# Will this change to a Trainium2 kernel pass its check?

The kernel runs 3 model parts in a row (gemma1b, dsv2, olmo1) on the 8 cores of one Trainium2 chip. It is written with Tile and Bass and kept as a source tree under src/, which a build step joins into one file. The check builds it, runs it in the instruction-level simulator with the race detector on, and compares the outputs with a reference. The source before the change passes.

## The change

~~~diff
--- a/src/common/stream.py
+++ b/src/common/stream.py
@@ -1,36 +1,35 @@
 class Stream:
-    DEPTH = 8
+    DEPTH, WINDOW, PIECE = 8, 4, 2048
     def __init__(self, tc):
-        self.tc, self.turn = tc, 0
+        self.tc, self.turn, self.flow = tc, 0, 0
         self.sems = [tc.alloc_semaphore(f"stream{i}") for i in range(self.DEPTH)]
+        self.flows = [tc.alloc_semaphore(f"flow{i}") for i in range(self.WINDOW)]
         self.left, self.ticks, self.need = tc.alloc_semaphore("left"), 0, 0
-    def sent(self, lanes, pause=()):
-        with lanes.section("sent", list(pause[:1])) as s:
+    def sent(self, lanes):
+        with lanes.section("sent", []) as s:
             s.pool.up(self.tc.nc.gpsimd.nop())
-            for t in pause:
-                self.tc.nc.gpsimd.wait_ge(s.pool.sem, s.pool.n)
-                s.pool.up(self.tc.nc.gpsimd.memset(t[:], 0.0))
             self.tc.nc.gpsimd.nop().then_inc(self.left, 1)
         self.ticks += 1
     def gate(self):
         self.need = self.ticks
-    def batch(self, *loads, queue=None):
-        queue = queue or self.tc.nc.sync
-        sem = self.sems[self.turn % self.DEPTH]
-        loads = list(loads)
+    def _issue(self, name, sem, queue, loads):
         tensors = list({id(load[0]): load[0] for load in loads}.values())
-        with self.tc.tile_critical(name=f"load{self.turn}", done={(sem, 16 * len(loads)): [t[:] for t in tensors]}):
+        with self.tc.tile_critical(name=name, done={(sem, 16 * len(loads)): [t[:] for t in tensors]}):
             if self.need:
                 queue.wait_ge(self.left, self.need)
                 self.need = 0
             for tensor, source, *dst in loads:
                 queue.dma_start(dst[0] if dst else tensor[:], source).then_inc(sem, 16)
+    def batch(self, *loads, queue=None):
+        self._issue(f"load{self.turn}", self.sems[self.turn % self.DEPTH], queue or self.tc.nc.sync, list(loads))
         self.turn += 1
     def run(self, batches):
         for loads in batches:
-            self.batch(*loads)
-def pieces(tensor, source, cuts, dst=None):
-    dst = tensor[:] if dst is None else dst
-    edges = [0, *cuts, source.shape[1]]
-    return [(tensor, source[:, a:z, :], dst[:, a:z, :]) for a, z in zip(edges, edges[1:])]
+            for tensor, source, *dst in loads:
+                dst = dst[0] if dst else tensor[:]
+                step = source.shape[1] if len(source.shape) < 3 else max(1, self.PIECE // (2 * source.shape[2]))
+                for at in range(0, source.shape[1], step):
+                    piece = slice(at, min(at + step, source.shape[1]))
+                    self._issue(f"flow{self.flow}", self.flows[self.flow % self.WINDOW], self.tc.nc.sync, [(tensor, source[:, piece], dst[:, piece])])
+                    self.flow += 1
 
--- a/src/dsv2/layer.py
+++ b/src/dsv2/layer.py
@@ -1,12 +1,9 @@
 from src.common.consts import ACT, ALU, gain
-from src.common.stream import pieces
 from src.dsv2.config import GEMMA_TILES as G, TILES
 def rows(env, name):
     return env.ins["dsv2_" + name].rearrange("(k p) n -> p k n", p=128)
 def attention_loads(env, m):
-    loads = {name: (w, rows(env, name)) for w, name in ((m.wkv, "w_kv"), (m.wq, "w_q"), (m.lift, "w_lift"))}
-    loads["w_o"] = pieces(m.wo, rows(env, "w_o"), (1,))
-    return loads
+    return {name: (w, rows(env, name)) for w, name in ((m.wkv, "w_kv"), (m.wq, "w_q"), (m.lift, "w_lift"), (m.wo, "w_o"))}
 def _fold(nc, s, m, c, w, k, freed, parts):
     g = lambda k: gain(c, "dsv2_g_a")[:, k : k + 1]
     if k + G < TILES:
--- a/src/dsv2/plan.py
+++ b/src/dsv2/plan.py
@@ -1,8 +1,8 @@
 from src.common.arena import BF16, CONST, F32, WEIGHT as W, WORK as A
 TABLE = {
-    "wkv": (W + 69312, [128, 16, 576], BF16),
-    "wq": (W + 87744, [128, 16, 384], BF16),
-    "wqr": (W + 100032, [128, 9, 128], BF16),
+    "wkv": (W + 69504, [128, 16, 576], BF16),
+    "wq": (W + 87936, [128, 16, 384], BF16),
+    "wqr": (W + 100224, [128, 9, 128], BF16),
     "lift": (W + 104128, [128, 4, 512], BF16),
     "wo": (W + 108224, [128, 2, 2048], BF16),
     "gate0": (W + 116480, [128, 5568], BF16),
--- a/src/gemma1b/plan.py
+++ b/src/gemma1b/plan.py
@@ -5,11 +5,11 @@
     "wv": (W + 4608, [128, 9, 256], BF16),
     "wq": (W + 9216, [128, 9, 256], BF16),
     "wo": (W + 13824, [128, 2, 1152], BF16),
-    "gate": (W + 22080, [128, 9, 864], BF16),
-    "up0": (W + 37632, [128, 4, 864], BF16),
-    "up1": (W + 44544, [128, 5, 864], BF16),
-    "down0": (W + 53184, [128, 7, 640], BF16),
-    "down1": (W + 62144, [128, 7, 512], BF16),
+    "gate": (W + 22272, [128, 9, 864], BF16),
+    "up0": (W + 37824, [128, 4, 864], BF16),
+    "up1": (W + 44736, [128, 5, 864], BF16),
+    "down0": (W + 53376, [128, 7, 640], BF16),
+    "down1": (W + 62336, [128, 7, 512], BF16),
     "xo": (A, [128, 1152], BF16),
     "xt": (A + 2304, [128, 9, 48], F32),
     "sq": (A + 4032, [128, 9, 48], BF16),
@@ -30,7 +30,6 @@
     "qsq": (A + 18240, [128, 2, 192], BF16),
     "rq": (A + 19008, [128, 2], F32),
     "rs2": (A + 19072, [128, 48], F32),
-    "pause": (W + 79744, [128, 1024], BF16),
     "qt": (A + 19776, [128, 2, 192], BF16),
     "sm": (A + 20544, [128, 2, 384], F32),
     "p": (A + 23616, [128, 2, 384], BF16),
--- a/src/schedule.py
+++ b/src/schedule.py
@@ -66,46 +66,36 @@
         r.gather(0, g.kvo[:])
         stream.sent(env.lanes)
         stream.gate()
-        lifts = g_layer.lift_loads(env, g)
-        stream.run(([wo], [lifts[0]], [lifts[1]]))
+        stream.run(([wo], *([load] for load in g_layer.lift_loads(env, g))))
         setup.fill_queries(nc, env.lanes, env.arena, env.c, t)
         setup.mask(nc, env.lanes, env.c, t)
         g_queries.run(env, g)
+        more, lowers = d_layer.attention_loads(env, d), g_layer.lower_loads(env, g)
+        stream.run(([more["w_kv"]], *lowers, [more["w_q"]]))
         g_entry.residual(env, g)
         g_scores.run(env, g)
         setup.load_rest(nc, env.ins, env.c, t)
         g_mix.run(env, g)
         r.scatter(1, g.yhead0[:])
         r.scatter(2, g.yhead1[:])
-        stream.sent(env.lanes)
-        stream.gate()
-        stream.batch(lifts[2])
+        d_ffn.prepare(env, d.gate0, d.gate1, d.up0, d.up1)
+        stream.run(([more["w_lift"]], [more["w_o"]], *([load] for load in d_layer.lift_loads(env, d))))
         g_attn_out.run(env, g)
         r.gather(3, g.h20[:])
         r.gather(4, g.h21[:])
-        stream.sent(env.lanes, [g.pause])
         r.gather(5, g.h2c[:])
         setup.fill_rest(nc, env.lanes, env.arena, env.c, t)
 def gemma_ffn(env, g, d):
-    stream = env.stream
-    stream.gate()
-    down0, down1 = g_layer.lower_loads(env, g)
-    more = d_layer.attention_loads(env, d)
-    stream.run(([more["w_kv"]], down0, down1, [more["w_q"]], [more["w_lift"]], more["w_o"]))
-    d_ffn.prepare(env, d.gate0, d.gate1, d.up0)
     d_keys.prepare(env, d)
     keys = d_layer.fold_kv(env, d, lambda i: range(3 * i - 12, 3 * i - 9) if i >= 4 else ())
     queries = d_layer.fold_q(env, d, lambda i: (i - 2,) if 2 <= i < 8 else range(6, 9) if i == 8 else ())
     g_ffn.first(env, g, keys, queries)
 def dsv2_attention(env, d, g, o):
     nc, tc, stream = env.nc, env.tc, env.stream
-    lifts = d_layer.lift_loads(env, d)
+    more = o_layer.loads(env, o)
     with Round(tc, [g.sumsa0[:], g.sumsa1[:], d.yall0[:], d.yall1[:], d.latall[:]]) as r:
         r.scatter(0, g.parta0[:])
         r.scatter(1, g.parta1[:])
-        stream.sent(env.lanes)
-        stream.gate()
-        stream.batch(lifts[0])
         g_ffn.lift_piece(env, g, 0, 4)
         nc.scalar.preload_act_table_set(LOG_EXP)
         g_fold.run(env, g, False, d.y0a)
@@ -113,25 +103,23 @@
         r.gather(3, d.y0a[:, FOLDED:, :])
         d_latent.run(env, d)
         r.gather(4, d.lat[:])
-        stream.sent(env.lanes, [g.pause])
-        stream.gate()
-        stream.run([load] for load in lifts[1:3])
         nc.scalar.preload_act_table_set(GELU)
         g_ffn.lift_piece(env, g, 4, 7, banks=(3, 4, 6))
-        d_ffn.prepare(env, d.up1)
         d_ffn.prepare_lower(env, d)
-        stream.batch(lifts[3])
+        stream.run(d_layer.lower_loads(env, d))
         nc.scalar.preload_act_table_set(LOG_EXP)
         d_queries.squares(env, d)
         d_queries.products(env, d, 0)
         d_queries.products(env, d, 1)
+        stream.run([load] for load in more["k"])
         d_queries.turn(env, d)
         d_keys.rotary(env, d)
         d_keys.run(env, d)
     env.nc.gpsimd.tensor_copy(env.c.y0t[:, :, :OWN], d.y0a[:])
     d_scores.run(env, d)
+    stream.run((more["qkv"][:1], more["qkv"][2:]))
 def dsv2_out(env, d, g, o):
-    stream = env.stream
+    stream, more = env.stream, o_layer.loads(env, o)
     with Round(env.tc, [d.sumsx[:], d.sums0[:], d.sums1[:], d.hall2a[:], d.hall2b0[:], d.hall2b1[:], g.sumsb[:]]) as r:
         d_mix.start(env, d)
         r.scatter(0, d.partx[:])
@@ -139,23 +127,19 @@
         r.scatter(1, d.part0[:])
         d_mix.products(env, d, 1)
         r.scatter(2, d.part1[:])
+        stream.run((more["qkv"][1:2],))
         g_ffn.lower_piece(env, g, 0, 4)
         d_attn_out.run(env, d, False)
         r.gather(3, d.h2a[:])
         g_ffn.lower_piece(env, g, 4, 9)
         r.scatter(6, g.partb[:])
+        stream.run((more["v"],))
         d_attn_out.run(env, d, True)
         r.gather(4, d.h2b0[:])
         r.gather(5, d.h2b1[:])
-        stream.sent(env.lanes, [g.pause, g.pause, g.pause])
         env.nc.scalar.preload_act_table_set(SILU)
         d_ffn.lift(env, d)
 def dsv2_ffn(env, d, g, o):
-    stream = env.stream
-    stream.gate()
-    stream.run(d_layer.lower_loads(env, d))
-    more = o_layer.loads(env, o)
-    stream.run((more["k"][:2], more["k"][2:]))
     env.nc.scalar.preload_act_table_set(LOG_EXP)
     g_fold.start(env, g, True)
     d_ffn.pack_more(env, d)
@@ -170,13 +154,10 @@
     into = [d.sumsa[:], o.hall[:], o.mixall[:], d.sumsb0[:], d.sumsb1[:], o.res[:], y0[:], y1[0][:], y1[1][:], o.rows[:]]
     with Round(tc, into) as r:
         r.scatter(0, d.parta[:])
-        env.stream.sent(env.lanes)
-        env.stream.gate()
-        more = o_layer.loads(env, o)
-        env.stream.run((more["qkv"][:1], more["qkv"][1:]))
         g_output.own(env, g, y0)
         r.to_rank0(6, g.nat[:48, :], g_output.place(y0))
         d_ffn.lift_piece(env, d, 3, 6)
+        env.stream.run((o_layer.loads(env, o)["wo"],))
         nc.scalar.preload_act_table_set(LOG_EXP)
         d_fold.first(env, d)
         o_cache.run(env, o, 0)
@@ -185,9 +166,6 @@
         o_entry.finish(env, o)
         r.gather(1, o.h[:])
         r.scatter(5, d.y1t[:, :, 0:6].rearrange("p (s n) t -> p s n t", s=8))
-        env.stream.sent(env.lanes)
-        env.stream.gate()
-        env.stream.run((more["v"], more["wo"]))
         o_scores.prepare(env, o)
         o_cache.run(env, o, 2)
         o_cache.run(env, o, 3)
~~~

## Review

The diff moves wkv, wq, wqr, gate, up and down tiles by 192 bytes and removes the tile pause. This look at src/dsv2/plan.py, named in the diff, asks where each moved tile ends and what lies behind it.

~~~text
$ cat -n src/dsv2/plan.py | sed -n '1,80p'
1	from src.common.arena import BF16, CONST, F32, WEIGHT as W, WORK as A
2	TABLE = {
3	    "wkv": (W + 69312, [128, 16, 576], BF16),
4	    "wq": (W + 87744, [128, 16, 384], BF16),
5	    "wqr": (W + 100032, [128, 9, 128], BF16),
6	    "lift": (W + 104128, [128, 4, 512], BF16),
7	    "wo": (W + 108224, [128, 2, 2048], BF16),
8	    "gate0": (W + 116480, [128, 5568], BF16),
9	    "gate1": (W + 127616, [128, 5568], BF16),
10	    "up0": (W, [128, 5568], BF16),
11	    "up1": (W + 11136, [128, 5568], BF16),
12	    "down0": (W + 22272, [128, 6, 1024], BF16),
13	    "down1": (W + 34560, [128, 6, 1024], BF16),
14	    "wkr": (A + 25152, [128, 9, 128], BF16),
15	    "wtmp": (A + 39712, [128, 2, 576], F32),
16	    "y0a": (CONST + 5536, [128, 9, 32], BF16),
17	    "yall0": (W + 138752, [128, 8, 5, 32], BF16),
18	    "yall1": (W + 141312, [128, 8, 4, 32], BF16),
19	    "sqall": (W + 143360, [128, 9, 256], BF16),
20	    "rsq": (A + 53952, [128, 2], F32),
21	    "xga": (A + 13280, [128, 16, 6], F32),
22	    "xgb": (A + 13664, [128, 16, 26], F32),
23	    "sq": (A + 15328, [128, 9, 32], BF16),
24	    "sqa": (A + 15328, [128, 16, 6], BF16),
25	    "sqb": (A + 15520, [128, 16, 26], BF16),
26	    "lv": (A + 13280, [128, 4, 256], BF16),
27	    "rs": (A + 17376, [128, 32], F32),
28	    "lat": (A + 17504, [128, 5, 32], BF16),
29	    "latg": (A + 17824, [128, 4, 32], F32),
30	    "lsq": (A + 18336, [128, 4, 32], BF16),
31	    "lrs": (A + 18592, [128, 32], F32),
32	    "mixa": (A + 18720, [128, 2, 48], BF16),
33	    "mixb": (A + 18912, [128, 2, 208], BF16),
34	    "latall": (A + 29920, [128, 8, 5, 32], BF16),
35	    "q": (A + 32480, [128, 3, 256], BF16),
36	    "kn": (A + 34016, [128, 2, 256], BF16),
37	    "kr": (A + 16352, [128, 2, 256], BF16),
38	    "v": (A + 36064, [128, 2, 256], BF16),
39	    "t": (A + 47008, [128, 2, 256], F32),
40	    "kt": (A + 20736, [128, 2, 256], F32),
41	    "sm": (W + 146944, [128, 4, 256], F32),
42	    "st": (A + 53888, [128, 16], F32),
43	    "p": (W + 138752, [128, 4, 256], BF16),
44	    "inv": (W + 140800, [128, 2, 256], F32),
45	    "pt": (W + 144896, [128, 2, 2, 256], BF16),
46	    "partx": (A + 37088, [128, 8, 16, 6], BF16),
47	    "part0": (A + 38624, [128, 8, 8, 26], BF16),
48	    "part1": (A + 41952, [128, 8, 8, 26], BF16),
49	    "sumsx": (A + 22848, [128, 8, 16, 6], BF16),
50	    "sums0": (A + 24384, [128, 8, 8, 26], BF16),
51	    "sums1": (A + 27712, [128, 8, 8, 26], BF16),
52	    "x1": (A + 32480, [128, 16, 32], F32),
53	    "h2a": (A + 16352, [128, 16, 6], BF16),
54	    "h2b0": (A + 16544, [128, 8, 26], BF16),
55	    "h2b1": (A + 16960, [128, 8, 26], BF16),
56	    "hall2a": (A + 3328, [128, 8, 16, 6], BF16),
57	    "hall2b0": (A + 4864, [128, 8, 8, 26], BF16),
58	    "hall2b1": (A + 8192, [128, 8, 8, 26], BF16),
59	    "ha": (A + 17504, [128, 16, 48], BF16),
60	    "hb0": (A + 37088, [128, 8, 208], BF16),
61	    "hb1": (A + 40416, [128, 8, 208], BF16),
62	    "act": (A + 34560, [128, 3, 208], F32),
63	    "hida": (A + 19744, [128, 6, 48], BF16),
64	    "hidb": (A, [128, 6, 208], BF16),
65	    "parta": (A + 23232, [128, 8, 16, 6], BF16),
66	    "sumsa": (A + 24768, [128, 8, 16, 6], BF16),
67	    "partb0": (A + 37920, [128, 8, 8, 26], BF16),
68	    "partb1": (A + 41248, [128, 8, 8, 26], BF16),
69	    "sumsb0": (A + 44576, [128, 8, 8, 26], BF16),
70	    "sumsb1": (A + 47904, [128, 8, 8, 26], BF16),
71	    "y1t": (A + 51232, [128, 16, 32], BF16),
72	    "nat0": (A + 23232, [128, 1024], BF16),
73	    "nat1": (A + 20736, [128, 1024], BF16),
74	}
~~~

Answer: wqr at its new place ends at 100224 + 9*128*2 = 102528, below lift at 104128, and up1 of dsv2 covers W+11136 to W+22272. This look at the Gemma table from the diff asks which tiles share up1's bytes and where pause lay.

~~~text
$ cat -n src/gemma1b/plan.py | sed -n '1,70p'
1	from src.common.arena import BF16, CONST, F32, WEIGHT as W, WORK as A
2	TABLE = {
3	    "wk0": (W, [128, 4, 256], BF16),
4	    "wk1": (W + 2048, [128, 5, 256], BF16),
5	    "wv": (W + 4608, [128, 9, 256], BF16),
6	    "wq": (W + 9216, [128, 9, 256], BF16),
7	    "wo": (W + 13824, [128, 2, 1152], BF16),
8	    "gate": (W + 22080, [128, 9, 864], BF16),
9	    "up0": (W + 37632, [128, 4, 864], BF16),
10	    "up1": (W + 44544, [128, 5, 864], BF16),
11	    "down0": (W + 53184, [128, 7, 640], BF16),
12	    "down1": (W + 62144, [128, 7, 512], BF16),
13	    "xo": (A, [128, 1152], BF16),
14	    "xt": (A + 2304, [128, 9, 48], F32),
15	    "sq": (A + 4032, [128, 9, 48], BF16),
16	    "xg": (A + 4896, [128, 9, 48], F32),
17	    "rs": (A + 49600, [128, 48], F32),
18	    "kprod": (A + 6624, [128, 4, 48], F32),
19	    "ksq": (A + 7392, [128, 2, 48], BF16),
20	    "krs": (A + 7584, [128, 48], F32),
21	    "kvo": (A + 7776, [128, 4, 48], BF16),
22	    "kvall": (A + 8160, [128, 8, 4, 48], BF16),
23	    "xgo": (A + 11232, [128, 9, 48], BF16),
24	    "xq": (W + 69312, [128, 2, 1152], BF16),
25	    "sqq": (W + 73920, [128, 9, 192], BF16),
26	    "xgq": (A + 20544, [128, 9, 192], BF16),
27	    "vt": (A + 47008, [128, 2, 384], BF16),
28	    "v": (A + 43168, [128, 3, 256], BF16),
29	    "qprod": (A + 15168, [128, 4, 192], F32),
30	    "qsq": (A + 18240, [128, 2, 192], BF16),
31	    "rq": (A + 19008, [128, 2], F32),
32	    "rs2": (A + 19072, [128, 48], F32),
33	    "pause": (W + 79744, [128, 1024], BF16),
34	    "qt": (A + 19776, [128, 2, 192], BF16),
35	    "sm": (A + 20544, [128, 2, 384], F32),
36	    "p": (A + 23616, [128, 2, 384], BF16),
37	    "inv": (A + 25152, [128, 192], F32),
38	    "qraw": (A + 25920, [128, 2, 192], F32),
39	    "kraw": (A + 27456, [128, 2, 48], F32),
40	    "pt": (A + 28224, [128, 3, 192], BF16),
41	    "st": (A + 29376, [128, 16], F32),
42	    "mix": (A + 29440, [128, 2, 192], BF16),
43	    "yhead0": (A + 15168, [128, 8, 5, 24], BF16),
44	    "yhead1": (A + 17088, [128, 8, 4, 24], BF16),
45	    "ysums0": (A + 49792, [128, 8, 5, 24], BF16),
46	    "ysums1": (A + 51712, [128, 8, 4, 24], BF16),
47	    "t": (A + 30208, [128, 9, 48], F32),
48	    "h20": (A + 31936, [128, 5, 32], BF16),
49	    "h21": (A + 32256, [128, 4, 32], BF16),
50	    "h2c": (A + 32512, [128, 9, 16], BF16),
51	    "x1": (A + 45280, [128, 9, 32], F32),
52	    "x1b": (CONST + 1920, [128, 9, 16], F32),
53	    "hall0": (A + 32800, [128, 8, 5, 32], BF16),
54	    "hall1": (A + 35360, [128, 8, 4, 32], BF16),
55	    "hallc": (A + 37408, [128, 8, 9, 16], BF16),
56	    "act": (A, [128, 3, 256], F32),
57	    "hida": (A + 3072, [128, 7, 256], BF16),
58	    "hidb": (A + 52096, [128, 7, 128], BF16),
59	    "parta0": (A + 6912, [128, 8, 5, 32], BF16),
60	    "parta1": (A + 9472, [128, 8, 4, 32], BF16),
61	    "partb": (A, [128, 8, 9, 16], BF16),
62	    "sumsa0": (A + 20544, [128, 8, 5, 32], BF16),
63	    "sumsa1": (A + 23104, [128, 8, 4, 32], BF16),
64	    "sumsb": (A + 49792, [128, 8, 9, 16], BF16),
65	    "fold": (A + 11520, [128, 9, 32], F32),
66	    "fsq": (A + 12672, [128, 9, 32], BF16),
67	    "nat": (A + 20736, [128, 1152], BF16),
68	}
~~~

The order of loads and readers decides the overlaps that the diff's new load places may open. This look at src/schedule.py, changed by the diff, asks which steps stand before and after the moved loads.

~~~text
$ cat -n src/schedule.py | sed -n '1,80p'
1	import src.dsv2.attn_out as d_attn_out
2	import src.dsv2.ffn as d_ffn
3	import src.dsv2.fold as d_fold
4	import src.dsv2.keys as d_keys
5	import src.dsv2.latent as d_latent
6	import src.dsv2.layer as d_layer
7	import src.dsv2.mix as d_mix
8	import src.dsv2.output as d_output
9	import src.dsv2.plan as d_plan
10	import src.dsv2.queries as d_queries
11	import src.dsv2.scores as d_scores
12	import src.gemma1b.attn_out as g_attn_out
13	import src.gemma1b.entry as g_entry
14	import src.gemma1b.ffn as g_ffn
15	import src.gemma1b.fold as g_fold
16	import src.gemma1b.keys as g_keys
17	import src.gemma1b.layer as g_layer
18	import src.gemma1b.mix as g_mix
19	import src.gemma1b.output as g_output
20	import src.gemma1b.plan as g_plan
21	import src.gemma1b.queries as g_queries
22	import src.gemma1b.scores as g_scores
23	import src.olmo1.cache as o_cache
24	import src.olmo1.entry as o_entry
25	import src.olmo1.layer as o_layer
26	import src.olmo1.mix as o_mix
27	import src.olmo1.output as o_output
28	import src.olmo1.plan as o_plan
29	import src.olmo1.scores as o_scores
30	import src.olmo1.token as o_token
31	from src.common import setup
32	from src.common.consts import GELU, LOG_EXP, SILU
33	from src.common.env import Env
34	from src.common.exchange import Round, on_rank0
35	from src.dsv2.config import FOLDED, OWN, SPLIT
36	def run(tc, ins, outs, stack):
37	    env = Env(tc, ins, stack)
38	    nc = env.nc
39	    g = env.arena.lay("gemma", g_plan.TABLE)
40	    d = env.arena.lay("dsv2", d_plan.TABLE)
41	    o = env.arena.lay("olmo", o_plan.TABLE)
42	    t = setup.place(nc, env.arena)
43	    with tc.manual_schedule():
44	        gemma_attention(env, g, d, t)
45	        gemma_ffn(env, g, d)
46	        dsv2_attention(env, d, g, o)
47	        dsv2_out(env, d, g, o)
48	        dsv2_ffn(env, d, g, o)
49	        tail(env, g, d, o, outs)
50	def gemma_attention(env, g, d, t):
51	    nc, tc, stream = env.nc, env.tc, env.stream
52	    wk0, wk1, wq, wv, wo = g_layer.attention_loads(env, g)
53	    nc.scalar.preload_act_table_set(LOG_EXP)
54	    pid = nc.sync.partition_id()
55	    norm, *gains = setup.first_gains(env.ins, t)
56	    for loads in ([norm], [wk0], [wk1], gains):
57	        stream.batch(*loads, queue=nc.scalar)
58	    rows = g_entry.own_rows(env.ins, g, pid), g_entry.query_rows(env.ins, g, pid)
59	    stream.run(([rows[0]], setup.own_angles(env.ins, t, pid), [wv], [rows[1]], [wq], setup.query_angles(env.ins, env.c, t, pid)))
60	    setup.identity(nc, env.lanes, env.c, t)
61	    with Round(tc, [g.kvall[:], g.ysums0[:], g.ysums1[:], g.hall0[:], g.hall1[:], g.hallc[:]]) as r:
62	        g_entry.own(env, g, t)
63	        setup.fill_gains(nc, env.lanes, env.arena, env.c, t)
64	        setup.fill_own(nc, env.lanes, env.arena, env.c, t)
65	        g_keys.run(env, g, t)
66	        r.gather(0, g.kvo[:])
67	        stream.sent(env.lanes)
68	        stream.gate()
69	        lifts = g_layer.lift_loads(env, g)
70	        stream.run(([wo], [lifts[0]], [lifts[1]]))
71	        setup.fill_queries(nc, env.lanes, env.arena, env.c, t)
72	        setup.mask(nc, env.lanes, env.c, t)
73	        g_queries.run(env, g)
74	        g_entry.residual(env, g)
75	        g_scores.run(env, g)
76	        setup.load_rest(nc, env.ins, env.c, t)
77	        g_mix.run(env, g)
78	        r.scatter(1, g.yhead0[:])
79	        r.scatter(2, g.yhead1[:])
80	        stream.sent(env.lanes)
~~~

Answer: up1 of dsv2 shares bytes with Gemma wq (W+9216) and wo (W+13824); wkv at W+69504 shares bytes with xq (W+69312 to W+73920) and sqq. Open hazards: a load ahead of the last reader of xq, wo or sqq; shared flow semaphores; a sync queue that blocks behind a wait; lost gates; tiles placed elsewhere in W. This look at g_entry, named in schedule.py lines 58 to 74, asks whether residual reads xq.

~~~text
$ cat -n src/gemma1b/entry.py | sed -n '1,70p'
1	from concourse import bass
2	from src.common import norms
3	from src.common.arena import half
4	from src.common.consts import ALU, EPS
5	from src.gemma1b.config import OWN, ROWS, TILES
6	def own_rows(ins, m, pid):
7	    return m.xo, ins["gemma1b_x"].rearrange("(j c) d -> c j d", c=8)[bass.ds(pid, 1), :, :].rearrange("o j d -> (o j) d"), m.xo[:OWN, :]
8	def query_rows(ins, m, pid):
9	    mine = ins["gemma1b_x"].rearrange("(s g p) d -> s p g d", s=2, p=ROWS)[bass.ds(pid % 2, 1), :, :, :]
10	    return m.xq, mine.rearrange("o p g d -> (o p) g d"), m.xq[:ROWS, :, :]
11	def _turned(nc, s, bank, rows, tokens, ident):
12	    spread = rows.rearrange("t (p k) -> t k p", k=TILES)
13	    for k in range(TILES):
14	        last = nc.tensor.transpose(half(bank)[:, tokens * k : tokens * k + tokens], spread[:, k, :], ident)
15	    return s.pe.up(last), half(bank)[:, : tokens * TILES].rearrange("p (n t) -> p n t", n=TILES)
16	def own(env, m, t):
17	    nc, c, b = env.nc, env.c, env.banks
18	    with env.lanes.section("gemma.own", [m.xo, m.xgo, m.sq, t.norm, t.norm32, c.ident, c.ones, c.eps, b[6]]) as s:
19	        dve = s.dve
20	        nc.vector.memset(c.ones[:], 1.0)
21	        for i, value in enumerate(EPS):
22	            nc.vector.memset(c.eps[:, i : i + 1], value)
23	        full, x = _turned(nc, s, b[6], m.xo[:OWN, :], OWN, c.ident[:OWN, :OWN])
24	        got = dve.up(nc.vector.tensor_scalar(t.norm32[:], t.norm[:], 1.0, None, ALU.add))
25	        nc.vector.wait_ge(dve.sem, got)
26	        nc.vector.wait_ge(s.pe.sem, full)
27	        xg = dve.up(nc.vector.tensor_tensor(m.xgo[:], x, norms.over_tokens(t.norm32[:], OWN), ALU.mult))
28	        nc.scalar.wait_ge(dve.sem, xg)
29	        s.act.up(norms.squares(nc, m.sq[:], x))
30	        s.free(dve, xg, m.xgo, t.norm32)
31	def query_uses(env, m, t):
32	    return [m.xq, m.xgq, m.sqq, t.norm32, env.c.ident, env.banks[4], env.banks[5]]
33	def turn_queries(env, s, m):
34	    return [_turned(env.nc, s, env.banks[4 + g], m.xq[:ROWS, g, :], ROWS, env.c.ident[:ROWS, :ROWS]) for g in range(2)]
35	def leave_queries(env, s, m, t, g, turned):
36	    nc, (full, x) = env.nc, turned[g]
37	    at = slice(ROWS * g, ROWS * g + ROWS)
38	    nc.vector.wait_ge(s.pe.sem, full)
39	    xg = s.dve.up(nc.vector.tensor_tensor(m.xgq[:, :, at], x, norms.over_tokens(t.norm32[:], ROWS), ALU.mult))
40	    nc.scalar.wait_ge(s.dve.sem, xg)
41	    s.act.up(norms.squares(nc, m.sqq[:, :, at], x))
42	    if g:
43	        s.free(s.dve, xg, m.xgq)
44	def residual(env, m):
45	    nc, c, b = env.nc, env.c, env.banks
46	    with env.lanes.section("gemma.residual", [m.xo, m.xt, c.ident, b[7]]) as s:
47	        for k in range(TILES):
48	            last = nc.tensor.transpose(half(b[7])[:, 48 * k : 48 * k + 48], m.xo[:OWN, 128 * k : 128 * k + 128], c.ident[:OWN, :OWN])
49	        own = s.pe.up(last)
50	        nc.vector.wait_ge(s.pe.sem, own)
51	        s.dve.up(nc.vector.tensor_copy(m.xt[:].rearrange("p n t -> p (n t)"), half(b[7])[:, 0:432]))
~~~

Answer: residual reads xo at lines 46 to 48 and not xq; xq and sqq stand in the list that query_uses returns at line 32. This grep asks where else src/common places tiles in WEIGHT or CONST regions, where pause is used, and where first_gains and place stand.

~~~text
$ grep -rnE 'WEIGHT|\(W( \+ [0-9]+)?,|CONST|\bpause\b|\.pieces|pieces\(|gemma_weight|def (prepare|lay|section|place|free|lift_loads|lower_loads|loads|first_gains|load_rest)\b|[^a-z]W \+' src/common
src/common/arena.py:4:CONST, WORK, WEIGHT, END = 0, 7616, 61696, 212800
src/common/arena.py:12:    def lay(self, prefix, table):
src/common/stream.py:7:    def sent(self, lanes, pause=()):
src/common/stream.py:8:        with lanes.section("sent", list(pause[:1])) as s:
src/common/stream.py:10:            for t in pause:
src/common/stream.py:32:def pieces(tensor, source, cuts, dst=None):
src/common/order.py:68:    def free(self, line, count, *tensors):
src/common/order.py:109:    def section(self, name, uses):
src/common/setup.py:3:from src.common.arena import BF16, F32, WEIGHT, half
src/common/setup.py:7:AT = WEIGHT + 138752
src/common/setup.py:23:def place(nc, arena):
src/common/setup.py:34:def first_gains(ins, t):
src/common/setup.py:48:def load_rest(nc, ins, c, t):
src/common/consts.py:3:from src.common.arena import BF16, CONST, F32
src/common/consts.py:15:    "ident": (CONST, [128, 128], BF16),
src/common/consts.py:16:    "ones": (CONST + 256, [128, 128], BF16),
src/common/consts.py:17:    "ident32": (CONST + 512, [128, 128], F32),
src/common/consts.py:18:    "turn32": (CONST + 1024, [128, 128], BF16),
src/common/consts.py:19:    "turn64": (CONST + 1280, [128, 128], BF16),
src/common/consts.py:20:    "gain": (CONST + 1536, [128, ROWS], F32),
src/common/consts.py:21:    "mask1": (CONST + 1920, [128, 2, 384], BF16),
src/common/consts.py:22:    "mask2": (CONST + 3456, [128, 2, 256], BF16),
src/common/consts.py:23:    "cos2": (CONST + 4480, [128, 256], BF16),
src/common/consts.py:24:    "sin2": (CONST + 4992, [128, 256], BF16),
src/common/consts.py:25:    "pos": (CONST + 5504, [128, 6], F32),
src/common/consts.py:26:    "eps": (CONST + 7424, [128, 6], F32),
src/common/consts.py:27:    "ones32": (CONST + 7456, [128, 1], F32),
src/common/consts.py:28:    "weights2": (CONST + 7488, [128, 2], BF16),
src/common/consts.py:29:    "cs1": (CONST + 5536, [128, 2, 48], BF16),
src/common/consts.py:30:    "csq": (CONST + 5728, [128, 2, 192], BF16),
src/common/consts.py:31:    "y0t": (CONST + 6528, [128, 9, 48], BF16),
~~~

Answer: src/common/setup.py places tiles from W+138752 on, past gate1's end at W+138752; the grep covered only src/common. The free and section methods stand in src/common/order.py lines 68 and 109. This look asks how a section takes and gives back its tiles.

~~~text
$ cat -n src/common/order.py | sed -n '50,129p'
50	        ins.then_inc(self.sem, 1)
51	        self.n += 1
52	        at = self.order.get(ins.ins.name, -1)
53	        self.last |= {name: self.n for i, name in self.open if i <= at}
54	        self.open = [(i, name) for i, name in self.open if i > at]
55	        self.marks.append({**self.known, self: self.n})
56	        return self.n
57	class Section:
58	    def __init__(self, tc, engines, name, sems, uses):
59	        self.tc, self.engines, self.name, self.uses, self.done = tc, engines, name, list(uses), {}
60	        self.lines = {e: Line(self, sems[e]) for e in ENGINES}
61	        self.early = set()
62	    def __enter__(self):
63	        self.pe, self.act, self.dve, self.pool = self.lines.values()
64	        self.ctx = self.tc.tile_critical(name=self.name, done=self.done)
65	        self.ctx.__enter__()
66	        self.engines.section = self
67	        return self
68	    def free(self, line, count, *tensors):
69	        self.done.setdefault((line.sem, count), []).extend(t[:] for t in tensors)
70	        self.early |= {id(t) for t in tensors}
71	    def release(self, *tensors):
72	        for line in self.lines.values():
73	            if line.n:
74	                self.free(line, line.n, *tensors)
75	    def warm(self):
76	        self.pool.up(self.tc.nc.gpsimd.nop())
77	    def tick(self, line):
78	        engine = getattr(self.engines, next(ENGINES[e] for e in ENGINES if self.lines[e] is line))
79	        engine.wait_ge(line.sem, line.n)
80	        line.up(engine.nop())
81	    def _users(self, name):
82	        users = [(line, line.last[name]) for line in self.lines.values() if name in line.last]
83	        users = users or [(line, line.n) for line in self.lines.values() if line.n]
84	        for line, n in users:
85	            if all(line.marks[n].get(other, 0) >= m for other, m in users):
86	                return [(line, n)]
87	        return users
88	    def __exit__(self, *exc):
89	        self.engines.section = None
90	        if exc[0] is None:
91	            for name in ENGINES.values():
92	                getattr(self.engines, name).flush()
93	            named = set(self.done)
94	            for t in self.uses:
95	                for line, n in self._users(t[:].tensor.name) if id(t) not in self.early else ():
96	                    while (line.sem, n) in named and n < line.n:
97	                        n += 1
98	                    self.done.setdefault((line.sem, n), []).append(t[:])
99	            for line in self.lines.values():
100	                assert not line.open, (self.name, line.open)
101	                if line.n:
102	                    self.done.setdefault((line.sem, line.n), [])
103	        return self.ctx.__exit__(*exc)
104	class Lanes:
105	    RING = 4
106	    def __init__(self, tc, engines):
107	        self.tc, self.engines, self.turn = tc, engines, 0
108	        self.sets = [{e: tc.alloc_semaphore(f"lane_{e}{i}") for e in ENGINES} for i in range(self.RING)]
109	    def section(self, name, uses):
110	        sems = self.sets[self.turn % self.RING]
111	        self.turn += 1
112	        return Section(self.tc, self.engines, name, sems, uses)
~~~

Answer: order.py lines 94 to 98 put each used tile that was not freed early on completion counts of a section, and lines 104 to 112 reuse 4 sets of semaphores, and hold no wait_ge for overlaps or reuse. This grep asks where lib defines tile_critical, manual_schedule and alloc_semaphore.

~~~text
$ grep -rnE 'def (tile_critical|manual_schedule|alloc_semaphore)|done *sem|done=|overlap' lib/concourse
(library or docs, not printed)
~~~

Answer: lib/concourse/tile_rust.pyi lines 667, 734 and 849 hold the three definitions. The diff loads up1 of dsv2 (W+11136 to W+22272) ahead of g_attn_out.run, and moves some of the olmo loads up into dsv2_attention. This grep asks who reads wo, wkv, wq, wqr and lift, and which olmo tiles lie in W.

~~~text
$ grep -rnE '\bm\.(wo|wkv|wqr?|wqr|lift)\b|^    "(k|wk|wq|wv|wo|qkv|v|kc|vc|k[0-9]|v[0-9]|w[a-z0-9]*|cache[a-z0-9]*)": \(W.*(32|16), |olmo.*\(W' src
src/olmo1/layer.py:9:        "qkv": [(m.wq, rows("w_q")), (m.wk, rows("w_k")), (m.wv, rows("w_v"))],
src/olmo1/plan.py:5:    "wq": (W + 96000, [128, 16, 256], BF16),
src/olmo1/plan.py:6:    "wk": (W + 104192, [128, 16, 256], BF16),
src/olmo1/plan.py:7:    "wv": (W + 138752, [128, 16, 256], BF16),
src/olmo1/token.py:5:    uses = [m.hall, m.wq, m.wk, m.wv, m.qk, m.turned, m.qr, m.vt, m.prod, c.turn64, c.gain, *b[:3]]
src/olmo1/token.py:8:        for i, w in enumerate((m.wq, m.wk, m.wv)):
src/gemma1b/mix.py:5:    with env.lanes.section("gemma.mix", [m.v, m.pt, m.mix, m.wo, m.yhead0, m.yhead1, *b[:2], *b[3:8]]) as s:
src/gemma1b/mix.py:16:            lambda n, k: m.wo[:, k, 128 * n : 128 * n + 128],
src/gemma1b/queries.py:6:    uses = [m.xgq, m.sqq, m.wq, m.qprod, m.qraw, m.qsq, m.qt, m.rq, c.ones, c.gain, c.eps, c.csq, b[6], b[1], b[3]]
src/gemma1b/queries.py:12:                last = nc.tensor.matmul(bank[:, :Q], m.wq[:, k, 128 * part : 128 * part + 128], m.xgq[:, k, :], start=k == 0, stop=k == TILES - 1)
src/gemma1b/layer.py:7:    return (m.wk0, k[:, :EARLY, :]), (m.wk1, k[:, EARLY:, :]), (m.wq, runs("w_q")), (m.wv, runs("w_v")), (m.wo, rows(env, "w_o"))
src/gemma1b/plan.py:6:    "wq": (W + 9216, [128, 9, 256], BF16),
src/dsv2/latent.py:7:    uses = [m.y0a, m.sq, m.rs, m.wkv, m.wkr, m.lat, m.latg, m.lsq, m.lrs, c.ones, c.gain, c.eps, b[5], b[6], b[7]]
src/dsv2/latent.py:14:                w = m.wkv[:, k, 128 * n : 128 * n + 128] if n < L else m.wkr[:, k, :]
src/dsv2/mix.py:5:    uses = [m.mixa, m.mixb, m.wo, m.partx, b[0], b[1], b[2], b[3]]
src/dsv2/mix.py:20:                    last = nc.tensor.matmul(bank[:, 48 * j : 48 * j + 48], m.wo[:, k, at : at + 128], m.mixa[:, k, :], start=k == 0, stop=k == 1)
src/dsv2/mix.py:35:    with env.lanes.section("dsv2.products", [m.mixb, m.wo, part, *banks]) as s:
src/dsv2/mix.py:39:            lambda n, k: m.wo[:, k, 128 * n : 128 * n + 128],
src/dsv2/queries.py:8:    with env.lanes.section("dsv2.queries", [y, m.wq, m.wqr, *b[:3]]) as s:
src/dsv2/queries.py:12:                w = m.wqr[:, k, :] if n == 2 else m.wq[:, k, 192 * n : 192 * n + 128]
src/dsv2/layer.py:7:    loads = {name: (w, rows(env, name)) for w, name in ((m.wkv, "w_kv"), (m.wq, "w_q"), (m.lift, "w_lift"))}
src/dsv2/layer.py:8:    loads["w_o"] = pieces(m.wo, rows(env, "w_o"), (1,))
src/dsv2/layer.py:28:            _fold(env.nc, s, m, env.c, m.wkv, k, freed, [(m.wkv[:, k, :512], lambda ap: ap[:, :512]), rotary])
src/dsv2/layer.py:29:    return (m.wkv, m.wkr, m.wtmp, env.c.gain), work
src/dsv2/layer.py:35:            rotary = heads(m.wqr[:, k, :]), lambda ap: heads(ap)[:, :, 128:192]
src/dsv2/layer.py:36:            _fold(env.nc, s, m, env.c, m.wq, k, freed, [(heads(m.wq[:, k, :])[:, :, :128], lambda ap: heads(ap)[:, :, :128]), rotary])
src/dsv2/layer.py:37:    return (m.wq, m.wqr, m.wtmp, env.c.gain), work
src/dsv2/plan.py:3:    "wkv": (W + 69312, [128, 16, 576], BF16),
src/dsv2/plan.py:4:    "wq": (W + 87744, [128, 16, 384], BF16),
src/dsv2/plan.py:5:    "wqr": (W + 100032, [128, 9, 128], BF16),
src/dsv2/keys.py:23:    with env.lanes.section("dsv2.keys", [m.latall, m.lv, m.lift, m.kn, m.v, *b]) as s:
src/dsv2/keys.py:27:                last = nc.tensor.matmul(b[h][:, :256], m.lift[:, k, 256 * h : 256 * h + 128], m.latall[:, :, k, :], start=k == 0, stop=k == L - 1)
src/dsv2/keys.py:33:                w = m.lift[:, k, :].rearrange("p (h e) -> p h e", h=2)[:, :, 128:256]
~~~

Answer: Gemma wo is read at src/gemma1b/mix.py 16, ahead of the moved up1 load; lift is read at src/dsv2/keys.py 27 and 33; olmo wk at W+104192 shares bytes with dsv2 wo. The regexp missed the cache tiles. This look at src/olmo1/plan.py asks where k and v lie, since the diff loads k ahead of d_keys.run.

~~~text
$ cat -n src/olmo1/plan.py | sed -n '1,50p'
1	from src.common.arena import BF16, F32, WEIGHT as W, WORK as A
2	TABLE = {
3	    **{f"k{i}": (W + 71424 + 6144 * i, [128, 24, 128], BF16) for i in range(4)},
4	    "v": (W + 46848, [128, 96, 128], BF16),
5	    "wq": (W + 96000, [128, 16, 256], BF16),
6	    "wk": (W + 104192, [128, 16, 256], BF16),
7	    "wv": (W + 138752, [128, 16, 256], BF16),
8	    "wo0": (W + 112384, [128, 8, 256], BF16),
9	    "wo1": (W + 146944, [128, 8, 256], BF16),
10	    "mean": (A + 3264, [128, 6], F32),
11	    "cen": (A + 2496, [128, 16, 6], F32),
12	    "cg": (A + 2880, [128, 16, 6], F32),
13	    "sq": (A + 20320, [128, 16, 6], BF16),
14	    "rs": (A + 20704, [128, 8], F32),
15	    "h": (A + 20512, [128, 16, 6], BF16),
16	    "hall": (A + 13280, [128, 8, 16, 6], BF16),
17	    "qk": (A + 14816, [128, 192], BF16),
18	    "turned": (A + 15200, [128, 192], F32),
19	    "qr": (A + 15968, [128, 192], BF16),
20	    "vt": (A + 16352, [128, 96], F32),
21	    "prod": (A + 16736, [128, 96], F32),
22	    "s": (A + 17120, [128, 96], F32),
23	    "st": (A + 17504, [128, 16], F32),
24	    "p": (A + 17568, [128, 128], BF16),
25	    "inv": (A + 17824, [128, 96], F32),
26	    "ps": (A + 11520, [128, 128], BF16),
27	    "pt": (A + 11776, [128, 2, 96], BF16),
28	    "new": (A + 18528, [128, 128], F32),
29	    "t": (A + 19040, [128, 96], F32),
30	    "mix": (A + 19424, [128, 2, 48], BF16),
31	    "mixall": (A + 52256, [128, 8, 2, 48], BF16),
32	    "res": (A + 30400, [128, 8, 2, 6], BF16),
33	    "yt": (A + 30592, [128, 96], BF16),
34	    "rows": (A + 7424, [128, 1792], BF16),
35	    "y": (A + 31296, [128, 256], BF16),
36	}
~~~

Answer: k0 to k3 lie at W+71424 to W+96000, over dsv2 wkv and wq but below lift, and latent.py 14 and queries.py 12, which read wkv and wq, stand ahead in order; v spans W+46848 to W+71424. The diff's run cuts axis 1 of source and destination alike. This grep asks which sources and destinations the load lists give and where prepare writes.

~~~text
$ grep -rnE 'ins\[|env\.ins|\brows\(|runs\(|def (_?lift|_?lower|prepare|loads|.*angles)|memset\(|_loads\(env, m\)|split\(|m\.(gate|up|down)[01]?\b' src
src/olmo1/layer.py:2:def loads(env, m):
src/olmo1/layer.py:3:    rows = lambda name: env.ins["olmo1_" + name].rearrange("(k p) n -> p k n", p=128)
src/olmo1/layer.py:4:    cache = lambda name: env.ins["olmo1_" + name].rearrange("b h (s j) e -> (h s) b (j e)", j=2)
src/olmo1/layer.py:6:    k, wo = cache("k_past"), rows("w_o")
src/olmo1/layer.py:9:        "qkv": [(m.wq, rows("w_q")), (m.wk, rows("w_k")), (m.wv, rows("w_v"))],
src/olmo1/scores.py:42:def prepare(env, m):
src/olmo1/scores.py:43:    env.nc.gpsimd.memset(m.pt[:], 0.0)
src/gemma1b/output.py:5:def rows(env, m):
src/gemma1b/output.py:8:        leave.rows(env.nc, s, (b[4], b[7]), c.ident, lambda k: c.y0t[:, k, :], OWN, TILES, m.nat)
src/gemma1b/layer.py:2:def rows(env, name):
src/gemma1b/layer.py:3:    return env.ins["gemma1b_" + name].rearrange("(k p) n -> p k n", p=128)
src/gemma1b/layer.py:4:def attention_loads(env, m):
src/gemma1b/layer.py:5:    runs = lambda name: env.ins["gemma1b_" + name].rearrange("(p k) n -> p k n", k=9)
src/gemma1b/layer.py:6:    k = runs("w_k")
src/gemma1b/layer.py:7:    return (m.wk0, k[:, :EARLY, :]), (m.wk1, k[:, EARLY:, :]), (m.wq, runs("w_q")), (m.wv, runs("w_v")), (m.wo, rows(env, "w_o"))
src/gemma1b/layer.py:8:def lift_loads(env, m):
src/gemma1b/layer.py:9:    up = rows(env, "w_up")
src/gemma1b/layer.py:10:    return (m.gate, rows(env, "w_gate")), (m.up0, up[:, :LATE, :]), (m.up1, up[:, LATE:, :])
src/gemma1b/layer.py:11:def lower_loads(env, m):
src/gemma1b/layer.py:15:    for t, columns in ((m.down0, slice(0, 128 * SPLIT)), (m.down1, slice(128 * SPLIT, WIDTH))):
src/gemma1b/layer.py:16:        down = env.ins["gemma1b_w_down"][:, columns]
src/gemma1b/ffn.py:7:def _lift(nc, s, m, banks, tiles, hid, moving, columns, split=0, between=None):
src/gemma1b/ffn.py:10:        lambda i, k: m.gate[:, k, AT[i] : AT[i] + ROWS[i]],
src/gemma1b/ffn.py:11:        lambda i, k: m.up0[:, k, AT[i] : AT[i] + ROWS[i]] if k < LATE else m.up1[:, k - LATE, AT[i] : AT[i] + ROWS[i]],
src/gemma1b/ffn.py:15:def _lower(nc, s, m, banks, outs, hid, out, ready, columns, halves=None, between=None):
src/gemma1b/ffn.py:16:    down = lambda n, k: m.down0[: ROWS[k], k, 128 * n : 128 * n + 128] if n < SPLIT else m.down1[: ROWS[k], k, 128 * (n - SPLIT) : 128 * (n - SPLIT) + 128]
src/gemma1b/ffn.py:24:    uses = [m.hall0, m.hall1, m.gate, m.up0, m.up1, m.down0, m.down1, m.act, m.hida, m.parta0, m.parta1, *b[:7]]
src/gemma1b/ffn.py:30:        s.release(m.hall0, m.hall1, m.gate, m.up0, m.up1, m.act, *b[:3])
src/gemma1b/ffn.py:33:def lift_piece(env, m, first, last, banks=(0, 1, 2)):
src/gemma1b/ffn.py:35:    with lanes.section("gemma.lift", [m.hallc, m.gate, m.up0, m.up1, m.act, m.hidb, *b[: min(3, last - first)]]) as s:
src/gemma1b/ffn.py:37:def lower_piece(env, m, first, last):
src/gemma1b/ffn.py:39:    with lanes.section("gemma.lower", [m.hidb, (m.down0, m.down1)[first // SPLIT], (m.down0, m.down1)[(last - 1) // SPLIT], m.partb, *b[3 : 3 + min(3, last - first)]]) as s:
src/gemma1b/heads.py:9:        raws.append(s.act.up(nc.scalar.activation(raw[:, i, :], bank, ACT.Copy, scale=gains[:, i : i + 1])))
src/gemma1b/entry.py:7:    return m.xo, ins["gemma1b_x"].rearrange("(j c) d -> c j d", c=8)[bass.ds(pid, 1), :, :].rearrange("o j d -> (o j) d"), m.xo[:OWN, :]
src/gemma1b/entry.py:9:    mine = ins["gemma1b_x"].rearrange("(s g p) d -> s p g d", s=2, p=ROWS)[bass.ds(pid % 2, 1), :, :, :]
src/gemma1b/entry.py:20:        nc.vector.memset(c.ones[:], 1.0)
src/gemma1b/entry.py:22:            nc.vector.memset(c.eps[:, i : i + 1], value)
src/schedule.py:55:    norm, *gains = setup.first_gains(env.ins, t)
src/schedule.py:58:    rows = g_entry.own_rows(env.ins, g, pid), g_entry.query_rows(env.ins, g, pid)
src/schedule.py:59:    stream.run(([rows[0]], setup.own_angles(env.ins, t, pid), [wv], [rows[1]], [wq], setup.query_angles(env.ins, env.c, t, pid)))
(110 lines in all)
~~~

Answer: gemma1b/ffn.py 24 to 39 hold the use lists of the sections that read gate, up and down, with lower_piece last on down, ahead of the v load; the 40 lines ended before src/dsv2, so its lists and prepare stay unseen. This look at src/dsv2/layer.py, changed by the diff, asks whether its lift and lower loads have destinations that an axis 1 cut matches, as gate0 is two-dimensional.

~~~text
$ cat -n src/dsv2/layer.py | sed -n '1,80p'
1	from src.common.consts import ACT, ALU, gain
2	from src.common.stream import pieces
3	from src.dsv2.config import GEMMA_TILES as G, TILES
4	def rows(env, name):
5	    return env.ins["dsv2_" + name].rearrange("(k p) n -> p k n", p=128)
6	def attention_loads(env, m):
7	    loads = {name: (w, rows(env, name)) for w, name in ((m.wkv, "w_kv"), (m.wq, "w_q"), (m.lift, "w_lift"))}
8	    loads["w_o"] = pieces(m.wo, rows(env, "w_o"), (1,))
9	    return loads
10	def _fold(nc, s, m, c, w, k, freed, parts):
11	    g = lambda k: gain(c, "dsv2_g_a")[:, k : k + 1]
12	    if k + G < TILES:
13	        term = m.wtmp[:, k % 2, : w.shape[2]]
14	        if k - 2 in freed:
15	            nc.scalar.wait_ge(s.dve.sem, freed[k - 2])
16	        nc.vector.wait_ge(s.act.sem, s.act.up(nc.scalar.activation(term, w[:, k + G, :], ACT.Copy, scale=g(k + G))))
17	    for to, columns in parts:
18	        if k + G < TILES:
19	            ins = nc.vector.scalar_tensor_tensor(to, columns(w[:, k, :]), g(k), columns(term), ALU.mult, ALU.add)
20	        else:
21	            ins = nc.vector.tensor_scalar(to, columns(w[:, k, :]), g(k), None, ALU.mult)
22	        freed[k] = s.dve.up(ins)
23	def fold_kv(env, m, tiles):
24	    freed = {}
25	    def work(s, i):
26	        for k in tiles(i):
27	            rotary = m.wkr[:, k, :].rearrange("p (r e) -> p r e", r=2), lambda ap: ap[:, 512:576].unsqueeze(1).to_broadcast([128, 2, 64])
28	            _fold(env.nc, s, m, env.c, m.wkv, k, freed, [(m.wkv[:, k, :512], lambda ap: ap[:, :512]), rotary])
29	    return (m.wkv, m.wkr, m.wtmp, env.c.gain), work
30	def fold_q(env, m, tiles):
31	    freed = {}
32	    heads = lambda ap: ap.rearrange("p (h e) -> p h e", h=2)
33	    def work(s, i):
34	        for k in tiles(i):
35	            rotary = heads(m.wqr[:, k, :]), lambda ap: heads(ap)[:, :, 128:192]
36	            _fold(env.nc, s, m, env.c, m.wq, k, freed, [(heads(m.wq[:, k, :])[:, :, :128], lambda ap: heads(ap)[:, :, :128]), rotary])
37	    return (m.wq, m.wqr, m.wtmp, env.c.gain), work
38	def lift_loads(env, m):
39	    out = []
40	    for name, tensors in (("w_gate", (m.gate0, m.gate1)), ("w_up", (m.up0, m.up1))):
41	        for i, t in enumerate(tensors):
42	            out.append((t, rows(env, name)[:, 8 * i : 8 * i + 8, :], t[:, : 8 * 684].rearrange("p (k n) -> p k n", k=8)))
43	    return out
44	def lower_loads(env, m):
45	    out = []
46	    for i, t in enumerate((m.down0, m.down1)):
47	        down = env.ins["dsv2_w_down"][:, 1024 * i : 1024 * i + 1024]
48	        out.append([(t, down[:640, :].rearrange("(k p) n -> p k n", p=128), t[:, :5, :]), (t, down[640:, :], t[:44, 5, :])])
49	    return out
~~~

Answer: src/dsv2/layer.py 42 and 48 pair source and destination axes, so axis 1 cuts match, and a two-dimensional row stays whole. Most open is the reuse of four flow semaphores. This look at lib/concourse/tile_rust.pyi, where the earlier grep put tile_critical at line 849, asks whether Tile waits before a done semaphore is reused and how it covers several writers of one tile.

~~~text
$ cat -n lib/concourse/tile_rust.pyi | sed -n '849,925p'
(library or docs, not printed)
~~~

Answer: lines 849 to 855 of tile_rust.pyi gave only the signature of tile_critical with its done map, so they do not show how a done semaphore is made ready for reuse or how several writers are covered. The byte layouts and most reader orders work out; semaphore reuse, the olmo wv overlap and prepare's engine stay open. Does the check pass the changed kernel?

## Verdict

1. The change cuts the loads given to stream.run into pieces on four flow semaphores, issues several of them earlier, drops several gates and pause, and moves tiles by 192 bytes.
2. Layout: dsv2 up1 ends at W+11136+11136 = 22272, formerly inside gate (22080), now at its start. Gemma down1 ends at 62336+7168 = 69504, where wkv starts; wqr ends at 102528, below lift at 104128.
3. up1 covers Gemma wo; mix.py 16 reads wo ahead of that load. residual (entry.py 46-48) reads xo, not xq; the section that lists sqq at queries.py 6 precedes the wkv load.
4. k0 to k3 share bytes with dsv2 wkv and wq; latent.py 14 and queries.py 12 stand ahead. The v load follows lower_piece(4, 9), reader of down. olmo wk follows the dsv2 wo products.
5. Cuts: layer.py 42 and 48 pair axis 1 of source and destination.
6. Open: olmo wv at W+138752 covers dsv2 p, inv and pt, whose readers were not opened; it is issued after d_scores.run, so likely ordered. The engine of d_ffn.prepare was not read.
7. Heaviest, open: flow semaphore reuse before earlier data is read. Old turns 11 (gate) and 19 (wo) shared a semaphore modulo 8, with gate read later in g_ffn.first, and passed. Tile likely orders reuse; this supports but does not close it. Likely result: passes.

Forecast: passes.

## The check

~~~text
tile_stack_gemma1b_dsv2_olmo1.py: 48 modules, 1953 lines
Relative error of output 0 in the simulator: 5.159e-03
Relative error of output 1 in the simulator: 6.776e-03
Relative error of output 2 in the simulator: 7.658e-03
1 passed
~~~

## What the pass rests on

The check passed, which leaves the reason open. The diff puts Gemma gate at W+22272, right behind dsv2 up1, whose preparation and load now precede the Gemma lift. This patch asks whether the 192-byte move of gate alone carries the earlier up1 fill: what does the check say when gate starts at W+22080 again?

The placement of Gemma gate at W+22272 keeps it clear of dsv2 up1, which spans W+11136 to W+22272. The lift loads fill gate first; d_ffn.prepare is now given up1 before the lift sections of src/gemma1b/ffn.py read gate. With gate at W+22080, the last 192 bytes of up1, behind the 8*684*2 = 10944 bytes of weights, lie on gate's first 192 bytes. The preparation likely writes them, so that the lift reads bytes last written through up1.

~~~diff
--- a/src/gemma1b/plan.py
+++ b/src/gemma1b/plan.py
@@ -5,7 +5,7 @@
     "wv": (W + 4608, [128, 9, 256], BF16),
     "wq": (W + 9216, [128, 9, 256], BF16),
     "wo": (W + 13824, [128, 2, 1152], BF16),
-    "gate": (W + 22272, [128, 9, 864], BF16),
+    "gate": (W + 22080, [128, 9, 864], BF16),
     "up0": (W + 37824, [128, 4, 864], BF16),
     "up1": (W + 44736, [128, 5, 864], BF16),
     "down0": (W + 53376, [128, 7, 640], BF16),
~~~

The build likely succeeds, and the simulator stops with a bad read: a PE matmul of the Gemma lift reads gate where up1 was written last, reported as potentially conflicting with up1.

~~~text
tile_stack_gemma1b_dsv2_olmo1.py: 48 modules, 1953 lines
E   concourse.bass_interp.WorkerFailure: Worker process crashed during simulation: 1 (exit code 1), 4 (exit code 1), 5 (exit code 1), 6 (exit code 1), 8 (exit code 1)
E   Worker 1 raised RuntimeError: Attempt to read data for sbuf tensor timed_kernel/gemma_gate_116 (id: 29) accessed memory that's potentially conflicting with
E     - timed_kernel/dsv2_up1_183 (debug: Some(OpDebugInfo(OpDebugInfoData { op_name: None, tensorizer_id: None, filename: Some("tile_stack_gemma1b_dsv2_olmo1.py"), lineno: Some(22), bass_funcname: Some("common_arena__Arena.lay"), kernel_name: Some("test_tile_stack_gemma1b_dsv2_olmo1:timed_kernel"), 
E    [len(self.mem_ids) = 207]
E   caused by RuntimeError: in instruction I-1259: OpDebugInfo(OpDebugInfoData { op_name: None, tensorizer_id: None, filename: Some("tile_stack_gemma1b_dsv2_olmo1.py"), lineno: Some(87), bass_funcname: Some("common_order__Engine.__getattr__.<locals>.call"), kernel_name: Some("test_tile_stack_gemma1b_dsv2_olmo1:timed_kernel"), 
E   (The other workers' errors are in this exception's `raised`, and on stderr.)
1 failed
~~~

## Why

In src/gemma1b/plan.py the change moves gate from W+22080 to W+22272, where dsv2 up1 ends. src/schedule.py now prepares and loads dsv2 up1 in gemma_attention, ahead of the Gemma lift, which reads gate. The changed kernel passed; with gate alone back at W+22080, worker 1 stopped on a read of gemma_gate as potentially conflicting with dsv2_up1. The up1 load of src/dsv2/layer.py line 42 ends at W+22080, so d_ffn.prepare is the likely writer, but no run isolates it. The second run does not vary the flow semaphores and does not show why their reuse held. The 192-byte overlap of gate and dsv2 up1 held in the source before the change, with up1 prepared and loaded after the last Gemma lift piece, and failed with both ahead of the Gemma lift, an order that held once the tiles lay apart.

Read before the verdict: src/dsv2/plan.py:1-80, src/gemma1b/plan.py:1-70, src/schedule.py:1-80, src/gemma1b/entry.py:1-70, src/common/order.py:50-129, src/olmo1/plan.py:1-50, src/dsv2/layer.py:1-80, lib/concourse/tile_rust.pyi:849-925.
